# Will this change to a Trainium2 kernel pass its check?

The kernel runs 4 model parts in a row (aimv2, gmlpb, mamba370, rnnt) on the 8 cores of one Trainium2 chip. It is written with Tile and Bass and kept as a source tree under src/, which a build step joins into one file. The check builds it, runs it in the instruction-level simulator with the race detector on, and compares the outputs with a reference. The source before the change passes.

## The change

~~~diff
--- a/src/common/sends.py
+++ b/src/common/sends.py
@@ -9,7 +9,7 @@
     def __init__(self, env, index):
         self.env, self.out = env, env.outs[index]
         self.box = env.nc.dram_tensor(f"outbox{index}", list(self.out.shape), BF16)
-    def send(self, parts):
+    def send(self, parts, own=True):
         env, box, x = self.env, self.box, self.env.exchange
         sem = x.sem()
         for arm in env.tc.SwitchCoreId([POOL], n=ARMS):
@@ -17,13 +17,15 @@
             for rows, view in parts:
                 if rank:
                     x.point(arm.logical, rank, view(box, rank), rows, sem)
-                else:
+                elif own:
                     env.nc.gpsimd.dma_start(out=view(box, 0), in_=rows)
             if rank == 0:
                 x.cc.wait_inc(sem, INCS * len(parts), acquire=[box[:, :]])
-    def store(self, views):
+    def store(self, views, rows=()):
         for arm in self.env.tc.SwitchCoreId([SP], n=ARMS):
             if arm.logical % CORES == 0:
+                for src, view in rows:
+                    self.env.nc.sync.dma_start(out=view(self.out, 0), in_=src)
                 for view in views:
                     self.env.nc.sync.dma_start(out=view(self.out), in_=view(self.box))
 
--- a/src/rnnt/mlp.py
+++ b/src/rnnt/mlp.py
@@ -54,5 +54,7 @@
     for d in range(DK):
         nc.tensor.transpose(out=ps[:, d, :], in_=y3T[:, d, :], identity=env.consts.ident[:])
     nc.vector.tensor_copy(out=y[:], in_=ps[:].rearrange("p k d -> p (k d)"))
-    env.outbox[3].send(seq_parts(y))
+    parts = seq_parts(y)
+    env.outbox[3].send(parts, own=False)
+    env.outbox[3].store([lambda t: t[:, :].rearrange("(i s) d -> i s d", s=48)[:, 6:, :]], parts)
 
--- a/src/rnnt/recur.py
+++ b/src/rnnt/recur.py
@@ -29,8 +29,8 @@
         nc.vector.tensor_tensor(out=trail[:, :, i, :], in0=d[:], in1=n[:], op=ALU.add)
         nc.vector.tensor_tensor(out=state[:], in0=d[:], in1=n[:], op=ALU.add)
         old = state[:]
-        bg("y2", 1)
-        bg("c", 0 if i < 3 else 2 if i < 7 else 1)
+        bg("y2", 2)
+        bg("c", 0 if i < 4 else 2 if i < 8 else 1)
     use(env, LOG_EXP)
     return trail
 
--- a/src/schedule.py
+++ b/src/schedule.py
@@ -58,6 +58,8 @@
             warm(env, 16, 3)
             gmlpb.finish()
             mamba.enter()
+            gmlpb.emit()
+            bg.finish("rest")
             bg.finish("m")
             bg("c", 7)
             mamba.scan()
@@ -67,17 +69,15 @@
                 pass
             bg("c", 9)
             mamba.finish()
-            gmlpb.emit()
-            bg.finish("rest")
-            rnnt.prm.fetch("w_o", "w_mup", "w_mdown")
+            rnnt.prm.fetch("w_o")
+            for half in range(2):
+                store(env, "ab", half)
+            env.outbox[1].store([lambda t: t[:, :]])
+            rnnt.prm.fetch("w_mup", "w_mdown")
             bg.add("y2", mamba.rest())
             rnnt.recur()
-            store(env, "ab", 0)
-            env.outbox[1].store([lambda t: t[:, :]])
-            rnnt.finish()
             env.outbox[2].store([lambda t: t[:, :]])
             for half in range(2):
                 store(env, "c", half)
-            store(env, "ab", 1)
-            env.outbox[3].store([lambda t: t[:, :]])
+            rnnt.finish()
 
~~~

## Review

The change moves gmlpb.emit, the output stores and rnnt.finish, shifts the y2 and c background pace, and bypasses outbox3 for rank 0. The order of the stages lives in src/schedule.py, which the change edits. In what order do the stages, background steps and stores stand now?

~~~text
$ cat -n src/schedule.py | sed -n '1,80p'
1	from concourse import mybir
2	from src.aimv2 import mlp_tp
3	from src.aimv2 import plan as aimv2_plan
4	from src.aimv2.emit import store
5	from src.aimv2.stages import Aimv2
6	from src.common import consts, vectors
7	from src.common.background import Background, warm
8	from src.common.env import Env
9	from src.common.exchange import Exchange
10	from src.common.pipeline import Pipeline
11	from src.common.sends import Outbox
12	from src.common.stream import Stream
13	from src.gmlpb import plan as gmlpb_plan
14	from src.gmlpb.stages import Gmlpb
15	from src.mamba370 import plan as mamba_plan
16	from src.mamba370.stages import Mamba
17	from src.rnnt import plan as rnnt_plan
18	from src.rnnt.stages import Rnnt
19	E = mybir.EngineType
20	STAGES = "start a_norm a_qkv a_att a_oproj a_mlp a_mlp2 g_in g_spat g_out m_in m_mix m_out r_in r_rec r_mlp end".split()
21	REMOTE = "got_ab got_c h2_ab part_got0 part_got1 g_side_all g_got m_h_all m_y1T_all m_got".split()
22	def run(tc, ins, outs):
23	    bufs = consts.BUFS | aimv2_plan.bufs() | gmlpb_plan.bufs() | mamba_plan.bufs() | rnnt_plan.bufs()
24	    with Env(tc, ins, outs, STAGES, bufs) as env:
25	        env.stream, env.background, env.pipeline = Stream(env), Background(), Pipeline(env)
26	        env.outbox = [Outbox(env, i) for i in range(4)]
27	        bg = env.background
28	        env.boxes = mlp_tp.boxes(env)
29	        env.exchange = Exchange(env, REMOTE, [o.box for o in env.outbox] + env.boxes, 20)
30	        with env.exchange.open(), tc.manual_schedule(engines={E.PE, E.Activation, E.DVE, E.SP, E.Pool}):
31	            vectors.clear_rows(env, ("aimv2", "gmlpb", "mamba", "rnnt", "long_row", "short_row", "tiny_row"))
32	            env.consts = consts.Consts(env)
33	            aimv2, gmlpb, mamba, rnnt = Aimv2(env), Gmlpb(env), Mamba(env), Rnnt(env)
34	            aimv2.attend(gmlpb.prm.load_early)
35	            gmlpb.prm.gains((5, 6, 7))
36	            warm(env, 5, 4)
37	            aimv2.cross()
38	            for layer in (mamba, rnnt):
39	                layer.prm.load_small()
40	            stores = list(gmlpb.prm.turn_pos(range(4), (4, 5, 6, 7)))
41	            for keep in stores + list(gmlpb.prm.turn_pos((4, 5), (4, 5))):
42	                keep()
43	            gmlpb.prm.vec.turn(6)
44	            warm(env, 8, 4)
45	            bg.add("rest", aimv2.rest())
46	            aimv2.feed_forward(gmlpb.prm.load_in)
47	            env.stream.hold(aimv2.mlp.last)
48	            mamba.prm.load()
49	            gmlpb.prm.sort_pos()
50	            gmlpb.norm()
51	            gmlpb.project(aimv2.first_rows)
52	            bg.add("m", mamba.prm.prepare())
53	            bg("m", 5)
54	            warm(env, 8, 2)
55	            gmlpb.spatial()
56	            gmlpb.prm.load_out()
57	            bg("c", 1)
58	            warm(env, 16, 3)
59	            gmlpb.finish()
60	            mamba.enter()
61	            bg.finish("m")
62	            bg("c", 7)
63	            mamba.scan()
64	            mamba.prm.load_out(0, 16)
65	            rnnt.prm.fetch("w_in", "w_back")
66	            for _ in mamba.prm.prepare_out(0, 16):
67	                pass
68	            bg("c", 9)
69	            mamba.finish()
70	            gmlpb.emit()
71	            bg.finish("rest")
72	            rnnt.prm.fetch("w_o", "w_mup", "w_mdown")
73	            bg.add("y2", mamba.rest())
74	            rnnt.recur()
75	            store(env, "ab", 0)
76	            env.outbox[1].store([lambda t: t[:, :]])
77	            rnnt.finish()
78	            env.outbox[2].store([lambda t: t[:, :]])
79	            for half in range(2):
80	                store(env, "c", half)
~~~

src/schedule.py lines 59 to 80 gave the current order: emit and the finish of "rest" follow mamba.finish. How does Outbox send and store, and which cores run the branches?

~~~text
$ cat -n src/common/sends.py | sed -n '1,28p'
1	from concourse import mybir
2	from concourse.replica_groups import get_cc_xor_peer_info
3	from src.common.arena import BF16
4	from src.common.exchange import ARMS, POOL
5	from src.common.tokens import CORES
6	SP = mybir.EngineType.SP
7	INCS = sum(get_cc_xor_peer_info(r, r).peer_dma_mask.bit_count() for r in range(1, CORES))
8	class Outbox:
9	    def __init__(self, env, index):
10	        self.env, self.out = env, env.outs[index]
11	        self.box = env.nc.dram_tensor(f"outbox{index}", list(self.out.shape), BF16)
12	    def send(self, parts):
13	        env, box, x = self.env, self.box, self.env.exchange
14	        sem = x.sem()
15	        for arm in env.tc.SwitchCoreId([POOL], n=ARMS):
16	            rank = arm.logical % CORES
17	            for rows, view in parts:
18	                if rank:
19	                    x.point(arm.logical, rank, view(box, rank), rows, sem)
20	                else:
21	                    env.nc.gpsimd.dma_start(out=view(box, 0), in_=rows)
22	            if rank == 0:
23	                x.cc.wait_inc(sem, INCS * len(parts), acquire=[box[:, :]])
24	    def store(self, views):
25	        for arm in self.env.tc.SwitchCoreId([SP], n=ARMS):
26	            if arm.logical % CORES == 0:
27	                for view in views:
28	                    self.env.nc.sync.dma_start(out=view(self.out), in_=view(self.box))
~~~

On rank 0, Outbox.send calls wait_inc with INCS times len(parts) and the box in acquire=, and Outbox.store has SP copy from the box to the output. Which views and rows does seq_parts give, and does the new slice from row 6 fit?

~~~text
$ cat -n src/common/tokens.py | sed -n '1,15p'
1	CORES = 8
2	A, B, C = 64, 32, 64
3	B0, C0 = CORES * A, CORES * (A + B)
4	SEQ = 60
5	def seq_views(send):
6	    return send[:, :, :SEQ].rearrange("p c (i j) -> p c i j", j=6), send[:, :, SEQ:]
7	def by_owner(nat, view):
8	    if view == "seq":
9	        return nat[:, :480].rearrange("p (i c j) -> p c i j", c=CORES, j=6)
10	    return nat[:, 480:512].rearrange("p (c j) -> p c j", c=CORES)
11	def seq_parts(rows):
12	    parts = [(rows[:SEQ, :], lambda out, r: out[:480, :].rearrange("(i c j) d -> c i j d", c=CORES, j=6)[r])]
13	    if rows.shape[0] > SEQ:
14	        parts.append((rows[SEQ:A, :], lambda out, r: out[480 + 4 * r : 484 + 4 * r, :]))
15	    return parts
~~~

How does the aimv2 background list step through "rest" and "c", and what sends stand in those steps?

~~~text
$ cat -n src/aimv2/stages.py | sed -n '1,67p'
1	from src.aimv2.attention import in_background, pipelined
2	from src.aimv2.config import PARTS
3	from src.aimv2.emit import rows, send
4	from src.aimv2.mlp import Mlp
5	from src.aimv2.mlp_tp import MlpTp
6	from src.aimv2.norm_in import NormIn, own_x, own_xT
7	from src.aimv2.oproj import normed, products
8	from src.aimv2.qkv import Qkv
9	from src.common.vectors import Vectors
10	class Aimv2:
11	    def __init__(self, env):
12	        self.env, ins = env, env.ins
13	        self.vec = Vectors(env, "aimv2", [("g_m", ins["aimv2_g_m"], 128)])
14	        self.qkv, self.mlp, self.tp = Qkv(env), Mlp(env), MlpTp(env)
15	    def attend(self, load_pos):
16	        env, qkv = self.env, self.qkv
17	        norm = NormIn(env, qkv)
18	        norm.load([0, 1])
19	        qkv.load_gain()
20	        for key, tiles in (("k", (2, 3)), ("q", (4, 5)), ("v", (6, 7, 8, 9))):
21	            qkv.load(key)
22	            norm.load(tiles)
23	        env.load_pid()
24	        own = {"ab": own_x(env, "ab")}
25	        self.vec.load()
26	        self.mlp.load_up(0, 2)
27	        self.w_o, self.got, self.mix = env.tile("w_o"), env.exchange.tiles["got_ab"], {p: env.tile(f"mix_{p}") for p in PARTS}
28	        env.stream.weights(self.w_o, (self.w_o[:], env.ins["aimv2_w_o"].rearrange("(k p) d -> p k d", p=128)))
29	        own["c"] = own_x(env, "c")
30	        load_pos()
31	        self.mlp.load_up(2, 3)
32	        self.mlp.load_down(0)
33	        self.xT = {}
34	        norm.run(lambda: self.xT.update(ab=own_xT(env, "ab", own["ab"], 0)))
35	        for n in pipelined(env, qkv, [(self.mix["ab"], i) for i in range(6)] + [(self.mix["c"], i) for i in (6, 7)]):
36	            if n == 6:
37	                env.exchange.broadcast(self.got[:], self.mix["ab"][:], rearrange="R p S k -> S p R k")
38	        self.xT["c"] = own_xT(env, "c", own["c"], 3)
39	        self.vec.turn(4)
40	    def cross(self):
41	        env = self.env
42	        self.x2, self.h2 = normed(env, "ab", products(env, "ab", self.w_o, self.got, (0, 1)), self.xT["ab"], self.vec, 2)
43	        env.exchange.swap(self.h2[:, 1], self.h2[:, 0])
44	        env.background.add("c", in_background(env, self.qkv, self.mix["c"], (8, 9)))
45	        env.background.add("c", self.rest_of_c())
46	    def feed_forward(self, load):
47	        self.env.y0T = self.mlp.run(self.h2, self.x2, {0: (load, lambda: self.mlp.load_down(1)), 4: (self.tp.load,)})
48	    def first_rows(self):
49	        self.env.y0_rows = rows(self.env, "ab", self.env.y0T, 0, 3)
50	    def rest(self):
51	        env = self.env
52	        yield from self.mlp.project(1, (4, 5))
53	        send(env, "ab", env.y0_rows, 0)
54	        send(env, "ab", rows(env, "ab", env.y0T, 1, 7), 1)
55	        yield
56	    def rest_of_c(self):
57	        env, got = self.env, self.env.exchange.tiles["got_c"]
58	        env.exchange.broadcast(got[:], self.mix["c"][:], rearrange="R p S k -> S p R k")
59	        yield
60	        ps = products(env, "c", self.w_o, got, (6, 7))
61	        yield
62	        x2, h2 = normed(env, "c", ps, self.xT["c"], self.vec, 4)
63	        yield
64	        yield from self.tp.run(x2, h2)
65	        for half in range(2):
66	            send(env, "c", rows(env, "c", self.tp.y0T, half, 5), half)
67	            yield
~~~

The steps of "rest" and "c" reach a send. What does store in src/aimv2/emit.py read, for halves 0 and 1 of ab and c?

~~~text
$ cat -n src/aimv2/emit.py | sed -n '1,17p'
1	from src.aimv2.config import PARTS
2	from src.common.arena import BF16
3	from src.common.tokens import A, B, B0, C, C0, CORES
4	def rows(env, part, y0T, half, bank):
5	    nc, n = env.nc, PARTS[part][0]
6	    ps, y = env.bank(bank, [n, 4, 128], BF16), env.tile(f"y0_{part}{half}")
7	    for k in range(4):
8	        nc.tensor.transpose(out=ps[:, k, :], in_=y0T[:, 4 * half + k, :], identity=env.consts.ident[:])
9	    nc.vector.tensor_copy(out=y[:], in_=ps[:].rearrange("p k d -> p (k d)"))
10	    return y
11	def send(env, part, y, half):
12	    cols = slice(512 * half, 512 * half + 512)
13	    parts = [(y[at : at + n, :], lambda out, r, n=n, base=base: out[base + n * r : base + n * r + n, cols]) for at, n, base in {"ab": ((0, A, 0), (A, B, B0)), "c": ((0, C, C0),)}[part]]
14	    env.outbox[0].send(parts)
15	def store(env, part, half):
16	    lo, hi = {"ab": (0, C0), "c": (C0, C0 + CORES * C)}[part]
17	    env.outbox[0].store([lambda t: t[lo:hi, 512 * half : 512 * half + 512]])
~~~

Old loop counts for "c" and new ones differ, and store of "c" now stands before rnnt.finish. How many steps does MlpTp.run yield?

~~~text
$ cat -n src/aimv2/mlp_tp.py | sed -n '1,53p'
1	from concourse import bass
2	from src.aimv2.config import DK, TP, TP_TILES
3	from src.aimv2.mlp import silu_times
4	from src.common.arena import BF16
5	from src.common.env import ALU
6	from src.common.tokens import C, CORES
7	def boxes(env):
8	    return [env.nc.dram_tensor(n, [CORES, 128, DK, C], BF16) for n in ("h2_c_box", "part_c_box")]
9	class MlpTp:
10	    def __init__(self, env):
11	        self.env = env
12	    def load(self):
13	        env, ins = self.env, self.env.ins
14	        self.w, self.w_dn = env.tile("w_guC"), env.tile("w_dnC")
15	        cols = bass.ds(env.pid * TP, TP)
16	        env.stream.weights(self.w, *((self.w[:, j], ins[f"aimv2_w_{key}"][:, cols].rearrange("(k p) h -> p k h", p=128)) for j, key in enumerate(("gate", "up"))))
17	        for m, (h0, n) in enumerate(TP_TILES):
18	            env.stream.load(self.w_dn[:n, m, :], ins["aimv2_w_down"][bass.ds(env.pid * TP + h0, n), :])
19	    def run(self, x2, h2):
20	        env, nc = self.env, self.env.nc
21	        box, back = env.boxes
22	        flat = env.tile("h2_c_all")[:].rearrange("p a b -> p (a b)").rearrange("p (r k n) -> p r k n", r=CORES, k=DK)
23	        env.exchange.broadcast(box[:], h2[:], repeat="R p k n -> S R p k n")
24	        yield
25	        env.stream.load(flat.rearrange("p r k n -> p r (k n)"), box[:].rearrange("r p k n -> p r (k n)"))
26	        yield
27	        hid = env.tile("hid_c")
28	        for m, (h0, n) in enumerate(TP_TILES):
29	            ps = [env.bank(b, [128, CORES, C]) for b in (4, 5)]
30	            for j in range(2):
31	                for k in range(DK):
32	                    nc.tensor.matmul(ps[j][:n], self.w[:, j, k, h0 : h0 + n], flat[:, :, k, :], start=k == 0, stop=k == DK - 1)
33	                    if k % 4 == 3:
34	                        yield
35	            silu_times(env, hid[:n, m, :], env.tile("act_c")[:n], *(p[:n].rearrange("p r c -> p (r c)") for p in ps))
36	            yield
37	        banks, part = env.banks([4, 5]), env.tile("part_c")
38	        for d in range(DK):
39	            ps = banks.tile([128, CORES, C])
40	            for m, (_, n) in enumerate(TP_TILES):
41	                nc.tensor.matmul(ps[:], self.w_dn[:n, m, 128 * d : 128 * d + 128], hid[:n, m, :], start=m == 0, stop=m == 2)
42	            nc.scalar.copy(out=part[:, :, d, :], in_=ps[:])
43	            yield
44	        sums, self.y0T = env.tile("sums_c"), env.tile("y0T_c")
45	        env.exchange.broadcast(back[:], part[:], rearrange="R p S d n -> S R p d n")
46	        env.stream.load(sums[:].rearrange("p r d n -> p r (d n)"), back[:].rearrange("r p d n -> p r (d n)"))
47	        yield
48	        ps = env.bank(4, [128, DK, C])
49	        for r in range(CORES):
50	            nc.tensor.matmul(ps[:], env.consts.ident[:], sums[:, r], start=r == 0, stop=r == CORES - 1)
51	            yield
52	        nc.vector.tensor_tensor(out=self.y0T[:], in0=ps[:], in1=x2[:], op=ALU.add)
53	        yield
~~~

The yields of MlpTp.run are one term of the "c" count. How many calls with which counts does src/aimv2/mlp.py make, and which banks does project use?

~~~text
$ cat -n src/aimv2/mlp.py | sed -n '26,70p'
26	        self.env.stream.weights(w, (w[:], src.rearrange("(h p) d -> p h d", p=128)))
27	        self.down[half] = w
28	    def run(self, h2, x2, loads):
29	        env, nc, banks = self.env, self.env.nc, self.env.banks([0, 1])
30	        self.hid, self.y0T, self.x2 = env.tile("hid_ab"), env.tile("y0T_ab"), x2
31	        use(env, EXP_TANH)
32	        for m, (w, i) in enumerate(self.w):
33	            ps = banks.tile([128, 2, 2, N])
34	            for j in range(2):
35	                for k in range(DK):
36	                    ins = nc.tensor.matmul(ps[:, j], w[:, j, k, 128 * i : 128 * i + 128], h2[:, :, k, :], start=k == 0, stop=k == DK - 1)
37	            if m == 0:
38	                env.stream.hold(ins)
39	            for load in loads.get(m, ()):
40	                load()
41	            env.background("c", 0 if m == 0 else 2 if m + 1 == HT else 1)
42	            silu_times(env, self.hid[:, m], env.tile("act_ab")[:], ps[:, 0], ps[:, 1])
43	        use(env, LOG_EXP)
44	        steps = self.project(0, (2, 3))
45	        for _ in range(3):
46	            next(steps)
47	        env.background("rest", 2)
48	        env.background("c", 1)
49	        next(steps)
50	        return self.y0T
51	    def project(self, half, banks):
52	        env, nc = self.env, self.env.nc
53	        accs = [env.bank(b, [128, 2, 2, N]) for b in banks]
54	        for m in range(HT):
55	            for d in range(4):
56	                nc.tensor.matmul(accs[d // 2][:, d % 2], self.down[half][:, m, 128 * d : 128 * d + 128], self.hid[:, m], start=m == 0 and d % 2 == 0, stop=m == HT - 1 and d % 2 == 1)
57	            if m == HT // 2:
58	                yield
59	        yield
60	        mine, theirs, got = env.tile(f"part_own{half}"), env.tile(f"part_peer{half}"), env.exchange.tiles[f"part_got{half}"]
61	        for j, acc in enumerate(accs):
62	            cut = slice(2 * j, 2 * j + 2)
63	            (nc.scalar.copy if j else nc.vector.tensor_copy)(out=theirs[:, cut], in_=acc[:, :, 1])
64	        env.exchange.swap(got[:], theirs[:])
65	        for j, acc in enumerate(accs):
66	            cut, at = slice(2 * j, 2 * j + 2), 4 * half + 2 * j
67	            nc.vector.tensor_tensor(out=mine[:, cut], in0=acc[:, :, 0], in1=self.x2[:, at : at + 2], op=ALU.add)
68	        yield
69	        self.last = nc.vector.tensor_tensor(out=self.y0T[:, 4 * half : 4 * half + 4], in0=mine[:], in1=got[:], op=ALU.add)
70	        yield
~~~

The "c" terms seen are 12 in the feed-forward and 1, 7, 9 in schedule.py. Another term of the length of "c" is in_background. How many yields does it make per tile?

~~~text
$ cat -n src/aimv2/attention.py | sed -n '73,89p'
73	def in_background(env, qkv, mix, tiles):
74	    for i in tiles:
75	        b = Block(env, qkv, mix, i, 4, (7, 7))
76	        b.scores()
77	        b.top_of_row()
78	        yield
79	        b.exp()
80	        yield
81	        b.turn()
82	        yield
83	        b.values()
84	        b.inverse()
85	        b.divide()
86	        yield
87	        b.turn_back(b.ps[1])
88	        b.emit()
89	        yield
~~~

The in_background read gives the length of the first chain. What is the complete list of background advances in src?

~~~text
$ grep -rnE 'background\(|bg\(|bg\.|background\.|env\.background|DK, .*= |^DK|STEPS.*=' src
src/aimv2/stages.py:44:        env.background.add("c", in_background(env, self.qkv, self.mix["c"], (8, 9)))
src/aimv2/stages.py:45:        env.background.add("c", self.rest_of_c())
src/aimv2/mlp.py:41:            env.background("c", 0 if m == 0 else 2 if m + 1 == HT else 1)
src/aimv2/mlp.py:47:        env.background("rest", 2)
src/aimv2/mlp.py:48:        env.background("c", 1)
src/aimv2/plan.py:35:        b[f"w_gu{i}"] = Buf([128, 2, DK, 128 * n], BF16, "a_norm", "a_mlp" if i == 0 else "a_mlp2")
src/aimv2/plan.py:40:            f"xT_{part}": Buf([128, DK, n], BF16, "a_norm" if part == "ab" else "a_att", up),
src/aimv2/plan.py:47:            f"h2_{part}": Buf([128, 2, DK, n] if part == "ab" else [128, DK, n], BF16, "start" if part == "ab" else o, up),
src/aimv2/plan.py:48:            f"y0T_{part}": Buf([128, DK, n], BF16, "a_mlp" if part == "ab" else "m_out", end),
src/aimv2/attention.py:73:def in_background(env, qkv, mix, tiles):
src/schedule.py:25:        env.stream, env.background, env.pipeline = Stream(env), Background(), Pipeline(env)
src/schedule.py:27:        bg = env.background
src/schedule.py:45:            bg.add("rest", aimv2.rest())
src/schedule.py:52:            bg.add("m", mamba.prm.prepare())
src/schedule.py:53:            bg("m", 5)
src/schedule.py:57:            bg("c", 1)
src/schedule.py:61:            bg.finish("m")
src/schedule.py:62:            bg("c", 7)
src/schedule.py:68:            bg("c", 9)
src/schedule.py:71:            bg.finish("rest")
src/schedule.py:73:            bg.add("y2", mamba.rest())
src/gmlpb/stages.py:33:        env.background("rest", 1)
src/gmlpb/stages.py:36:        env.background("c", 1)
src/gmlpb/stages.py:42:        env.background("c", 1)
src/gmlpb/stages.py:44:        env.background("rest", 1)
src/mamba370/mix.py:62:            env.background("c", 2)
src/rnnt/recur.py:5:    nc, trail, bg = env.nc, env.tile("r_trail"), env.background
src/rnnt/recur.py:32:        bg("y2", 1)
src/rnnt/recur.py:33:        bg("c", 0 if i < 3 else 2 if i < 7 else 1)
src/rnnt/config.py:1:STEPS, SEQS = 10, 6
src/rnnt/mlp.py:8:    nc, col, banks, bg = env.nc, prm.vec.col, env.banks([0, 1, 2, 3]), env.background
src/rnnt/mlp.py:31:    bg.finish("c")
~~~

The "c" chain has 5 yields for each of tiles 8 and 9, plus 3, MlpTp.run, and 2 sends. The list of advances adds gmlpb/stages.py lines 36 and 42 and mix.py line 62. How many times does line 62 there run?

~~~text
$ cat -n src/mamba370/mix.py | sed -n '1,67p'
1	from src.common.arena import BF16
2	from src.common.env import ACT, ALU
3	from src.common.tables import EXP_TANH, use
4	from src.common.tokens import by_owner, seq_views
5	from src.mamba370.config import E, MYH, REST, T, TILES
6	class Mix:
7	    def __init__(self, env, prm, proj, decay):
8	        self.env, self.prm, self.proj, self.decay = env, prm, proj, decay
9	        self.ut = proj.u[:, :, 3:]
10	        self.send, self.cb, self.vdt = (env.tile(f"m_{n}") for n in ("send", "cb", "vdt"))
11	        self.run, self.arg, self.link = {}, {}, {}
12	    def pairs(self):
13	        nc, ut, cb = self.env.nc, self.ut, self.cb
14	        for b in range(TILES):
15	            ps, n = self.env.bank(6 + b % 2, [128, T]), T - 128 * b
16	            nc.tensor.matmul(ps[:, :n], ut[:, 2, 128 * b : 128 * b + 128], ut[:, 3, 128 * b :], start=True, stop=True)
17	            nc.vector.tensor_copy(out=cb[:, 128 * b : 128 * b + 128], in_=ps[:, :128])
18	            if b in REST:
19	                at, w = REST[b]
20	                nc.vector.tensor_copy(out=cb[:, at : at + w], in_=ps[:, 128:n])
21	    def values(self):
22	        nc = self.env.nc
23	        for b in range(TILES):
24	            ps = self.env.bank(6 + b % 2, [128, 2, 128], BF16)
25	            for c in range(2):
26	                nc.tensor.transpose(out=ps[:, c, :], in_=self.ut[:, c, 128 * b : 128 * b + 128], identity=self.env.consts.ident[:])
27	            dt = self.proj.dt[:, b, :].unsqueeze(2).to_broadcast([128, MYH, E])
28	            nc.vector.tensor_tensor(out=self.vdt[:, b].rearrange("p (h e) -> p h e", e=E), in0=ps[:].rearrange("p c (h e) -> p (c h) e", e=E), in1=dt, op=ALU.mult)
29	    def masked(self, h, bank):
30	        env, nc = self.env, self.env.nc
31	        self.run[h], self.arg[h] = self.decay.along(h, bank), env.tile("m_arg")
32	        for b in range(TILES):
33	            cut = slice(128 * b, 128 * b + 128)
34	            nc.vector.scalar_tensor_tensor(out=self.arg[h][:, cut], in0=self.run[h][:, cut], scalar=self.decay.minus_run[:, b, h : h + 1], in1=env.consts.causal[:], op0=ALU.add, op1=ALU.add)
35	    def fade(self, h):
36	        nc, fade = self.env.nc, self.env.tile("m_fade")
37	        nc.scalar.activation(out=fade[:, :T], in_=self.arg[h][:], func=ACT.Exp)
38	        for b, (at, n) in REST.items():
39	            nc.scalar.activation(out=fade[:, at : at + n], in_=self.run[h][:, T - n :], func=ACT.Exp, bias=self.decay.minus_run[:, b, h : h + 1])
40	        self.link[h] = fade
41	    def product(self, h, rows):
42	        nc, fade = self.env.nc, self.link[h]
43	        nc.vector.tensor_tensor(out=fade[:], in0=fade[:], in1=self.cb[:], op=ALU.mult)
44	        for b in range(TILES):
45	            val = self.vdt[:, b, E * h : E * h + E]
46	            nc.tensor.matmul(rows[:, 128 * b : 128 * b + 128], val, fade[:, 128 * b : 128 * b + 128], start=False, stop=b == TILES - 1)
47	            if b in REST:
48	                at, n = REST[b]
49	                nc.tensor.matmul(rows[:, T - n :], val, fade[:, at : at + n], start=False, stop=False)
50	    def heads(self):
51	        env, nc = self.env, self.env.nc
52	        accs = [env.bank(c, [128, T]) for c in range(2)]
53	        use(env, EXP_TANH)
54	        self.fade(0)
55	        for c in range(2):
56	            nc.tensor.matmul(accs[c][:], self.prm.skip[:, c, :], self.ut[:, c, :], start=True, stop=False)
57	        for h in range(MYH):
58	            if h + 1 < MYH:
59	                self.fade(h + 1)
60	            if h + 2 < MYH:
61	                self.masked(h + 2, 2 + h % 2)
62	            env.background("c", 2)
63	            self.product(h, accs[h // 2][E * (h % 2) : E * (h % 2) + E])
64	            if h % 2:
65	                c = h // 2
66	                for out, view in zip(seq_views(self.send[:, c]), ("seq", "rest")):
67	                    nc.vector.tensor_tensor(out=out, in0=by_owner(accs[c][:], view), in1=by_owner(self.proj.gate[:, c, :], view), op=ALU.mult)
~~~

The loop at mix.py line 62 may depend on constants. What values do DK and TP_TILES have in the config files?

~~~text
$ grep -rnE '^(DK|D,|TP_TILES|LOADS|T,|INNER|[A-Z_, ]+ =)' src
src/aimv2/config.py:2:T, D, DK = 1280, 1024, 8
src/aimv2/config.py:3:HEADS, E = 8, 128
src/aimv2/config.py:4:HID, HT, TP = 2816, 11, 352
src/aimv2/config.py:5:SCALE = 0.088388348
src/aimv2/config.py:6:CHUNKS = [(0, 512), (512, 512), (1024, 256)]
src/aimv2/config.py:7:TILES = T // 128
src/aimv2/config.py:8:PARTS = {"ab": (A + B, range(0, 6)), "c": (C, range(6, 10))}
src/aimv2/config.py:9:TP_TILES = [(0, 128), (128, 128), (256, 96)]
src/aimv2/config.py:10:LOADS = [(0, 4), (4, 4), (8, 3)]
src/aimv2/norm_in.py:9:DVE_SQUARES = (3, 7)
src/aimv2/mlp.py:5:N = 96
src/aimv2/mlp.py:6:COLS = 128 * HT
src/aimv2/attention.py:5:HALF = TILES // 2
src/aimv2/oproj.py:4:HALF = DK // 2
src/schedule.py:19:E = mybir.EngineType
src/schedule.py:20:STAGES = "start a_norm a_qkv a_att a_oproj a_mlp a_mlp2 g_in g_spat g_out m_in m_mix m_out r_in r_rec r_mlp end".split()
src/schedule.py:21:REMOTE = "got_ab got_c h2_ab part_got0 part_got1 g_side_all g_got m_h_all m_y1T_all m_got".split()
src/common/tokens.py:1:CORES = 8
src/common/tokens.py:2:A, B, C = 64, 32, 64
src/common/tokens.py:4:SEQ = 60
src/common/sends.py:6:SP = mybir.EngineType.SP
src/common/sends.py:7:INCS = sum(get_cc_xor_peer_info(r, r).peer_dma_mask.bit_count() for r in range(1, CORES))
src/common/arena.py:5:LIMIT, BANK = 208 * 1024, 2048
src/common/stream.py:2:SYNC = mybir.DependencyInfo(mybir.DependencyClass.Sync, mybir.DependencyReason.DATA)
src/common/stream.py:3:RING, PIECE = 4, 320 * 1024
src/common/tables.py:1:LOG_EXP, EXP_TANH = "natural_log_exp_and_others", "exp_and_others"
src/common/tables.py:2:GELU, SILU, SIGMOID = "gelu_apprx_tanh_and_others", "silu_and_others", "sigmoid_and_others"
src/common/consts.py:3:LAST = "end"
src/common/consts.py:4:BUFS = {
src/common/env.py:4:ALU, ACT, AX = mybir.AluOpType, mybir.ActivationFunctionType, mybir.AxisListType
src/common/exchange.py:5:GROUP = [list(range(CORES))]
src/common/exchange.py:6:ARMS = 128
src/common/exchange.py:7:POOL = mybir.EngineType.Pool
src/common/shards.py:1:ALL = ("core_a", "core_b", "hbm")
src/gmlpb/config.py:1:T, D, DK = 768, 512, 4
src/gmlpb/config.py:2:HALF, MY, P = 1536, 192, 96
src/gmlpb/config.py:3:CT = HALF // P
src/gmlpb/config.py:4:TILES = T // 128
src/gmlpb/config.py:5:N = 96
src/mamba370/config.py:1:T, D, DK = 512, 512, 4
(59 lines in all)
~~~

mix.py line 62 runs once per head. "c" thus has 12+2+1+7+2*MYH+9 steps before recur, and MYH is likely 4. What is MYH in the config, which is the last term of the "c" count, and from which stage do the y0_ab buffers live?

~~~text
$ grep -rnE 'MYH.* = |y0_|len\(self\.w\)|self\.w[ .]*(=|append|\+=)' src
src/aimv2/stages.py:49:        self.env.y0_rows = rows(self.env, "ab", self.env.y0T, 0, 3)
src/aimv2/stages.py:53:        send(env, "ab", env.y0_rows, 0)
src/aimv2/mlp.py:22:            self.w += [(w, m) for m in range(n)]
src/aimv2/plan.py:55:            b[f"y0_{part}{half}"] = Buf([n, 512], BF16, "g_in" if part == "ab" else "r_in", "end")
src/aimv2/qkv.py:6:        self.hT, self.w = env.tile("hT"), env.tile("w_qkv")
src/aimv2/emit.py:6:    ps, y = env.bank(bank, [n, 4, 128], BF16), env.tile(f"y0_{part}{half}")
src/gmlpb/out.py:12:    nc.vector.tensor_tensor(out=y1[:], in0=ps[:], in1=env.y0_rows[:], op=ALU.add)
src/mamba370/config.py:2:HEADS, MYH, E, N = 32, 4, 64, 128
~~~

MYH is 4 (mamba370/config.py line 2), so 39 steps of "c" precede the recurrence. Buffers y0_ab live from g_in. How does the check come out?

## Verdict

1. Length of "c": in_background yields 5 for each of two tiles (10), rest_of_c 3, MlpTp.run 1+1+15+8+1+8+1 = 35, the two sends 2: 50 steps. The send of half 1 runs in step 50.
2. Steps before the recurrence: aimv2/mlp.py 9+2+1 = 12, gmlpb/stages.py 2, schedule.py 1+7+9 = 17, mix.py 2*4 = 8: 39. The old loop adds 8+3 = 11, giving 50. The new loop adds 8+2 = 10, giving 49.
3. Step 50 now comes from bg.finish("c") in rnnt/mlp.py line 31, inside rnnt.finish. The change puts store(env, "c", 1) ahead of rnnt.finish. Before, the stores of "c" followed it.
4. On rank 0, SP therefore reads columns 512 to 1023 of the c rows of outbox0 before the send and its wait_inc. The peers' remote writes therefore meet that read unordered. This weighs most. Wrong values is the alternative if the detector passes it.
5. Earlier finish of "rest": "c" stands at step 15, before banks 4 and 5 are taken in step 16. Both ab sends and emit precede their stores.
6. outbox3: rank 0 rows are positions 0 to 5 of each 48, the box covers 6 onward; the wait counts peers. Placement of addresses after the moves was not fully checked and stays open.

Forecast: data race.

## The check

~~~text
tile_stack_aimv2_gmlpb_mamba370_rnnt.py: 50 modules, 1728 lines
E   concourse.bass_interp.WorkerRaceCondition: Worker process crashed during simulation: 1 (exit code 1)
E   Worker 1 raised bass_rust.RaceCondition: Multi-core race on outbox0: prior op issued by core 3, current op issued by core 0 (detected on core 0)
E   READ(outbox0) without proper synchronization with prior op WRITE(outbox0) that updates collective_17_88 to 16, but this READ only waited on collective_17_88 >= 0. The current op is SDMA packets on HWDGE queue of SP (qSPDynamicHW) engines 0,1,2,3,4,5,6,7,8,9,10,11,12,13,14,15 (#177 on engine 0).
E   Prior Instruction I-5447 :  PL RemoteDMAHostgenTriggerAnt wait:S[monotonic_255]>=R[Pool_monotonic_255_cnt] out=[dt.bfloat16@outbox0_set+983552:[[1024, 64], [1, 512]]] in=[dt.bfloat16@y0_c1_0_5432_set:[[512, 64], [1, 512]]] local_sem_update=SyncUpdate(sync_type='semaphore', id=142, ant_name='DMAHOSTGEN2_88', update_mode='sem-add-imm', update_value=16, update_reg=None) dma_engine_masks=[65535] alu_ops=[0] n_srcs=[1] n_dsts=[1] dst_core_ids=[4] dst_routing_ids=[0] dst_write_sems=[125] dst_write_sem_names=['collective_17_88'] src_core_ids=[256] src_read_sems=[256] src_read_sem_names=['']  layer=timed_kernel
E   Current Instruction I-5352 :  SP DMACopy wait:S[DMASW0_88]>=32 out=[dt.bfloat16@out_0_set+786944:[[1024, 512], [1, 512]]] in=[dt.bfloat16@outbox0_set+786944:[[1024, 512], [1, 512]]] queue=qSPDynamicHW mode=Copy oob_is_err=True cce_op=AluOpType.bypass single_packet=False ant_dge_precooked=False  update:S[DMAHW1_88]+=16 layer=timed_kernel
E   Prior WRITE AP: PhysicalAccessPattern(ap=[[1024, 64], [1, 512]], offset=983552, dtype=dt.bfloat16, dynamic_ap_info=None, memref='outbox0', memsetref='outbox0_set', shape_register=None, bass_ap=None)
E   Current READ AP: PhysicalAccessPattern(ap=[[1024, 512], [1, 512]], offset=786944, dtype=dt.bfloat16, dynamic_ap_info=None, memref='outbox0', memsetref='outbox0_set', shape_register=None, bass_ap=None)
E   Shadow view of prior WRITE:2182
E   Shadow view of current READ:2439
E   Prior Instruction Traceback:
E     File "test_sim_stack_aimv2_gmlpb_mamba370_rnnt.py", line 1161, in test_tile_stack_aimv2_gmlpb_mamba370_rnnt
E       _rtest()
E     File "test_sim_stack_aimv2_gmlpb_mamba370_rnnt.py", line 867, in test_tile_stack_aimv2_gmlpb_mamba370_rnnt
E       _ret = tile_stack_aimv2_gmlpb_mamba370_rnnt_kernel(tc, ins, outs)
E     File "src/main.py:6, in tile_stack_aimv2_gmlpb_mamba370_rnnt_kernel
E       schedule__run(tc, ins, outs)
E     File "src/schedule.py:82, in schedule__run
E       rnnt.finish()
E     File "src/rnnt/stages.py:12, in finish
E       rnnt_mlp__emit(self.env, rnnt_mlp__mlp(self.env, self.prm, self.trail))
E     File "src/rnnt/mlp.py:31, in rnnt_mlp__mlp
E       bg.finish("c")
E     File "src/common/background.py:15, in finish
E       self(name, 10**6)
E     File "src/common/background.py:10, in __call__
E       next(chain[0])
E     File "src/aimv2/stages.py:66, in rest_of_c
E       aimv2_emit__send(env, "c", aimv2_emit__rows(env, "c", self.tp.y0T, half, 5), half)
E     File "src/aimv2/emit.py:14, in aimv2_emit__send
E       env.outbox[0].send(parts)
E     File "src/common/sends.py:19, in send
E       x.point(arm.logical, rank, view(box, rank), rows, sem)
E     File "src/common/exchange.py:31, in point
E       self.cc.remote_dma(dst, src, remote_sem=sem, pid=peer.peer_pid, routing_id=peer.peer_routing_id, dma_engine_mask=peer.peer_dma_mask)
E     File "concourse/tile.py", line 1128, in remote_dma
E   Current Instruction Traceback:
E     File "test_sim_stack_aimv2_gmlpb_mamba370_rnnt.py", line 1161, in test_tile_stack_aimv2_gmlpb_mamba370_rnnt
E       _rtest()
E     File "test_sim_stack_aimv2_gmlpb_mamba370_rnnt.py", line 867, in test_tile_stack_aimv2_gmlpb_mamba370_rnnt
...
E       env.outbox[0].store([lambda t: t[lo:hi, 512 * half : 512 * half + 512]])
E     File "src/common/sends.py:30, in store
E       self.env.nc.sync.dma_start(out=view(self.out), in_=view(self.box))
E   caused by RuntimeError: in instruction I-5352: OpDebugInfo(OpDebugInfoData { op_name: None, tensorizer_id: None, filename: Some("tile_stack_aimv2_gmlpb_mamba370_rnnt.py"), lineno: Some(751), bass_funcname: Some("common_sends__Outbox.store"), kernel_name: Some("test_tile_stack_aimv2_gmlpb_mamba370_rnnt:timed_kernel"), 
1 failed
~~~

## Finding the cause

The run answered with a race on outbox0 between the SP read of store and the write of core 3 from y0_c1, sent in bg.finish("c") at src/rnnt/mlp.py line 31. That is the hazard of step 50. Does finishing "c" ahead of the stores clear it, and does a further fault follow?

The race detector names a read of outbox0 by SP on core 0 (src/common/sends.py line 30) against a remote write by core 3 from y0_c1, the second half of part c. Chain "c" has 50 steps, and its second send runs in the last. 39 steps are traced before the recurrence. The changed src/rnnt/recur.py gives 4*2 + 2*1 = 10 where the old loop gave 4*2 + 3*1 = 11, so step 50 is left for bg.finish("c") in src/rnnt/mlp.py line 31. The change also moved store(env, "c", half) ahead of rnnt.finish. The read is therefore traced before the send and its wait_inc, and it waited on collective_17 for 0 only.

~~~diff
--- a/src/schedule.py
+++ b/src/schedule.py
@@ -76,6 +76,7 @@
             rnnt.prm.fetch("w_mup", "w_mdown")
             bg.add("y2", mamba.rest())
             rnnt.recur()
+            bg.finish("c")
             env.outbox[2].store([lambda t: t[:, :]])
             for half in range(2):
                 store(env, "c", half)
~~~

The last step of "c" is traced after the recurrence and before the stores, so the read of outbox0 waits for the arrivals of collective_17. The race should be gone, and the check likely passes with the early stores and the direct store of y3 kept.

~~~text
tile_stack_aimv2_gmlpb_mamba370_rnnt.py: 50 modules, 1729 lines
Relative error of output 0 in the simulator: 3.546e-03
Relative error of output 1 in the simulator: 5.654e-03
Relative error of output 2 in the simulator: 7.380e-03
Relative error of output 3 in the simulator: 8.677e-03
1 passed
~~~

## Why

The "c" chain has 50 steps, and its last one sends y0_c1 into outbox0. 39 steps precede the recurrence; the changed loop in src/rnnt/recur.py adds 10 where the old one added 11. Step 50 thus fell to bg.finish("c") in src/rnnt/mlp.py, inside rnnt.finish, while the change had moved store(env, "c", half) ahead of rnnt.finish. On core 0 the SP read of outbox0 had waited on collective_17 for 0 only, and RaceCondition paired it with core 3's write. With bg.finish("c") added in src/schedule.py right after rnnt.recur(), ahead of the "c" stores, the check passed. The runs do not test the new loop or the moved store alone. In these versions, the two that passed traced both sends of "c" before the stores of "c"; the one that failed traced the store of half 1 before its send.

Read before the verdict: src/schedule.py:1-80, src/common/sends.py:1-28, src/common/tokens.py:1-15, src/aimv2/stages.py:1-67, src/aimv2/emit.py:1-17, src/aimv2/mlp_tp.py:1-53, src/aimv2/mlp.py:26-70, src/aimv2/attention.py:73-89, src/mamba370/mix.py:1-67.
